# Will this change to a Trainium2 kernel pass its check?

The kernel runs 3 model parts in a row (mamba780, stable3, mt5d) on the 8 cores of one Trainium2 chip. It is written with Tile and Bass and kept as a source tree under src/, which a build step joins into one file. The check builds it, runs it in the instruction-level simulator with the race detector on, and compares the outputs with a reference. The source before the change passes.

## The change

~~~diff
--- a/src/mt5d/add_out.py
+++ b/src/mt5d/add_out.py
@@ -14,6 +14,8 @@
         for r in range(8):
             last = nc.tensor.matmul(ps, every[:, c.T * r:c.T * r + c.T], weights[:, r, cols], start=False, stop=r == 7)
         done = pe.up(last)
+        if not half:
+            at.added = done
         count, engine, copy = (dve, nc.vector, nc.vector.tensor_copy) if half else (act, nc.scalar, nc.scalar.copy)
         engine.wait_ge(pe.sem, done)
         ready.append((count.sem, count.up(copy(total[:, cols], ps))))
--- a/src/schedule.py
+++ b/src/schedule.py
@@ -23,12 +23,12 @@
     nc = g.nc
     with g.section("mamba in"):
         at.x = g.stream.vectors("m_x", nc.scalar, [(m.x, m.x[:], ins["mamba780_x"][:, :])])
-        at.w_pair = g.stream.vectors("m_pair", nc.scalar, m_load.pair(m, ins))
         at.early = g.stream.vectors("m_early", nc.scalar, m_load.early(m, ins))
         at.rows = g.stream.vectors("rows", nc.scalar, g.vectors.loads)
         at.pid = nc.sync.partition_id()
+        at.late = g.stream.vectors("m_late", nc.sync, m_load.late(m, ins, at.pid))
+        at.w_pair = g.stream.vectors("m_pair", nc.sync, m_load.pair(m, ins))
         m_load.gate(g, m, ins, at)
-        at.late = g.stream.vectors("m_late", nc.sync, m_load.late(m, ins, at.pid))
         m_load.weights(g, m, ins, at, at.pid)
         s_load.cache(g, s.k, ins["stable3_k_past"], range(1))
         g.stream.vectors("s_vectors", nc.sync, s_load.vectors(s, ins))
@@ -56,6 +56,9 @@
         switch(g, LOG_EXP)
     x.deal(m.every[:].bitcast(INT32), m.mine[:].bitcast(INT32), "R p S c -> S p R c")
     with g.section("turn a"):
+        s_load.head_weights(g, s, ins, at.pid)
+        s_load.rest_weights(g, s, ins, at.pid)
+        t_load.heads(g, ins, at.pid, ("w_q", "w_k", "w_v"), (t.wq, t.wk, t.wv))
         turns.turn("ADADADADADADAD")
     with g.section("mamba out"):
         finish.finish(g, m, at)
@@ -81,9 +84,7 @@
         v_loads = s_load.cache(g, s.v, ins["stable3_v_past"], range(8))
         nc.sync.wait_ge(*own)
         nc.sync.wait_ge(g.pe.sem, at.h_read)
-        v_loads += s_load.cache(g, s.v, ins["stable3_v_past"], range(8, 11))
-        s_load.head_weights(g, s, ins, at.pid)
-        v_loads += s_load.cache(g, s.v, ins["stable3_v_past"], range(11, 12))
+        v_loads += s_load.cache(g, s.v, ins["stable3_v_past"], range(8, 12))
         values.clear(g, s, at)
         project.turn(g, s, at, 0)
         queries.queries(g, s, at)
@@ -106,17 +107,9 @@
         softmax.weights(g, s, at, 2)
         nc.sync.wait_ge(g.pe.sem, at.scored)
         t_load.rows(g, ins, "mem", t.mem)
+        t_load.heads(g, ins, at.pid, ("w_ck", "w_cv", "w_cq"), (t.wck, t.wcv, t.wcq))
         for n in range(sc.THIRDS):
             values.values(g, s, at, v_loads, n)
-        nc.sync.wait_ge(g.pe.sem, g.pe.n)
-        g.stream.flight = 4
-        for names, tiles in ((("w_q", "w_k", "w_v"), (t.wq, t.wk, t.wv)), (("w_ck", "w_cv", "w_cq"), (t.wck, t.wcv, t.wcq))):
-            t_load.heads(g, ins, at.pid, names, tiles)
-        t_load.out_weights(g, ins, "w_o", t.wo)
-        s_load.rest_weights(g, s, ins, at.pid)
-        t_load.out_weights(g, ins, "w_co", t.wco)
-        for name, tile in (("w_gate", t.wg), ("w_up", t.wu), ("w_down", t.wd)):
-            t_load.rows(g, ins, name, tile)
         values.new_weights(g, s, at)
         values.finish(g, s, at)
     x.gather(s.every[:, :32 * sc.B].rearrange("p (r h b) -> p r h b", r=8, h=sc.HEADS), s.mix[:], "R p h b -> S p R h b")
@@ -137,6 +130,8 @@
     every1, every2 = (e[:].rearrange("p (r t) -> p r t", r=8) for e in (t.every1, t.every2))
     with g.section("own attention"):
         t_norm.norm(g, t, at, t.x, 0)
+        nc.sync.wait_ge(g.pe.sem, g.pe.n)
+        t_load.out_weights(g, ins, "w_o", t.wo)
         own_attention.projections(g, t, at)
         own_attention.scores(g, t, at)
         src.values()
@@ -147,6 +142,10 @@
     mid, tail = slice(0, sc.MID_OUT), slice(sc.MID_OUT, sc.REST_OUT)
     with g.section("cross attention"):
         halves = add_out.add_out(g, t, at, t.every1, t.wo, t.x, t.x1)
+        nc.sync.wait_ge(g.pe.sem, at.added)
+        t_load.out_weights(g, ins, "w_co", t.wco)
+        for name, tile in (("w_gate", t.wg), ("w_up", t.wu), ("w_down", t.wd)):
+            t_load.rows(g, ins, name, tile)
         t_norm.norm(g, t, at, t.x1, 1, halves)
         q = t_norm.project(g, t, at, t.wcq, 3)
         t_norm.spread(g, t, at)
@@ -160,12 +159,10 @@
     with g.section("cross out"):
         done = out.multiply(g, s, s.wo_rest, 7, tail)
         halves = add_out.add_out(g, t, at, t.every2, t.wco, t.x1, t.x2)
-        for half in halves:
-            nc.sync.wait_ge(*half)
-        g.stream.vectors("t_own", nc.sync, [(t.x2_own, t.x2_own[:], t.x2[:, bass.ds(at.pid * 96, 96)])], t.x2)
         out.add(g, s.y_rest, s.x_rest, 7, tail, done)
     x.gather(t.rests[:], s.y_rest[:], "R p c -> S p R c")
     with g.section("forward"):
+        g.stream.vectors("t_own", nc.sync, [(t.x2_own, t.x2_own[:], t.x2[:, bass.ds(at.pid * 96, 96)])], t.x2)
         t_norm.norm(g, t, at, t.x2, 2)
         switch(g, EXP_TANH)
         forward.hidden(g, t, at)
~~~

## Review

The diff moves many weight loads earlier or later and drops a wait on the tensor engine in "attention" and those on both halves of add_out. Which waits, sections and gathers stand in lines 1 to 80 of src/schedule.py before the change?

~~~text
$ cat -n src/schedule.py | sed -n '1,80p'
1	from types import SimpleNamespace
2	from concourse import mybir
3	import concourse.bass as bass
4	from src.common import consts
5	from src.common.clock import warm
6	from src.common.tables import EXP_TANH, LOG_EXP, switch
7	from src.mamba780 import conv, decay, finish, gate, links, mix
8	from src.mamba780 import load as m_load
9	from src.mamba780 import norm as m_norm
10	from src.mt5d import add_out, cross_attention, forward, own_attention, prepare, source
11	from src.mt5d import load as t_load
12	from src.mt5d import norm as t_norm
13	from src.stable3 import config as sc
14	from src.stable3 import keys, masks, out, project, queries, scores, softmax, values
15	from src.stable3 import load as s_load
16	from src.stable3 import norm as s_norm
17	Engine = mybir.EngineType
18	ORDERED = {Engine.PE, Engine.Activation, Engine.DVE, Engine.Pool}
19	INT32 = mybir.dt.int32
20	def by_core(columns):
21	    return columns.rearrange("t (r c) -> t r c", r=8)
22	def mamba(g, m, s, t, at, x, ins, outs, turns):
23	    nc = g.nc
24	    with g.section("mamba in"):
25	        at.x = g.stream.vectors("m_x", nc.scalar, [(m.x, m.x[:], ins["mamba780_x"][:, :])])
26	        at.w_pair = g.stream.vectors("m_pair", nc.scalar, m_load.pair(m, ins))
27	        at.early = g.stream.vectors("m_early", nc.scalar, m_load.early(m, ins))
28	        at.rows = g.stream.vectors("rows", nc.scalar, g.vectors.loads)
29	        at.pid = nc.sync.partition_id()
30	        m_load.gate(g, m, ins, at)
31	        at.late = g.stream.vectors("m_late", nc.sync, m_load.late(m, ins, at.pid))
32	        m_load.weights(g, m, ins, at, at.pid)
33	        s_load.cache(g, s.k, ins["stable3_k_past"], range(1))
34	        g.stream.vectors("s_vectors", nc.sync, s_load.vectors(s, ins))
35	        s_load.cache(g, s.k, ins["stable3_k_past"], range(1, 12))
36	        switch(g, LOG_EXP)
37	        at.ready = consts.build(g)
38	        at.cleared = links.clear(g, m)
39	        queries.clear(g, s)
40	        masks.masks(g, s, at)
41	        conv.diagonals(g, m, at, range(3, 5), at.early, 7)
42	        m_norm.norm(g, m, at)
43	        decay.steps(g, m, at)
44	        switch(g, EXP_TANH)
45	        conv.diagonals(g, m, at, range(0, 3), at.late, 6)
46	        at.pair = conv.conv(g, m, at, m.w_pair, at.w_pair, (3, 2), (4, 5))
47	        decay.fade(g, m, at)
48	        at.vectors = g.vectors.turn(g, at.rows, 7)
49	        gate.gate(g, m, at)
50	        links.links(g, m, at)
51	        conv.skips(g, m, at)
52	        at.val = conv.conv(g, m, at, m.w_val, at.w_val, (0, 3), (6, 7))
53	        links.weighted(g, m, at)
54	        mix.mix(g, m, at)
55	        mix.parts(g, m, at)
56	        switch(g, LOG_EXP)
57	    x.deal(m.every[:].bitcast(INT32), m.mine[:].bitcast(INT32), "R p S c -> S p R c")
58	    with g.section("turn a"):
59	        turns.turn("ADADADADADADAD")
60	    with g.section("mamba out"):
61	        finish.finish(g, m, at)
62	    x.gather(m.y0[:], m.y[:], "R p c -> S p R c")
63	    nc.gpsimd.dma_start(out=by_core(outs[0][:, :]), in_=m.y0[:])
64	    with g.section("turn b"):
65	        turns.turn("ADADADA")
66	def stable(g, m, s, t, at, x, ins, outs, turns):
67	    nc = g.nc
68	    with g.section("attention"):
69	        own = s_load.residual(g, s, m.y0, nc.gpsimd.partition_id())
70	        s_norm.stats(g, s, at, m.y0)
71	        nc.sync.wait_ge(g.dve.sem, at.arrived)
72	        weights = s_load.projections(g, s, ins)
73	        turns.turn("DA")
74	        s_norm.norm(g, s, at, m.y0)
75	        turns.turn("ADA")
76	        project.project(g, s, at, range(0, 1), weights)
77	        turns.turn("DA")
78	        project.project(g, s, at, range(1, 2), weights)
79	        turns.turn("DA")
80	        project.project(g, s, at, range(2, 5), weights)
~~~

Lines 24 to 65 showed the loads of section "mamba in" and that head_weights, rest_weights and the w_q heads would now be issued in "turn a", before finish and the y0 gather. In src/schedule.py from line 160 on, how do the sections "cross out" and "forward" use t_own and x2?

~~~text
$ cat -n src/schedule.py | sed -n '160,239p'
160	    with g.section("cross out"):
161	        done = out.multiply(g, s, s.wo_rest, 7, tail)
162	        halves = add_out.add_out(g, t, at, t.every2, t.wco, t.x1, t.x2)
163	        for half in halves:
164	            nc.sync.wait_ge(*half)
165	        g.stream.vectors("t_own", nc.sync, [(t.x2_own, t.x2_own[:], t.x2[:, bass.ds(at.pid * 96, 96)])], t.x2)
166	        out.add(g, s.y_rest, s.x_rest, 7, tail, done)
167	    x.gather(t.rests[:], s.y_rest[:], "R p c -> S p R c")
168	    with g.section("forward"):
169	        t_norm.norm(g, t, at, t.x2, 2)
170	        switch(g, EXP_TANH)
171	        forward.hidden(g, t, at)
172	        t_norm.spread(g, t, at)
173	        forward.activate(g, t, at)
174	        forward.parts(g, t, at)
175	    x.deal(t.every3[:], t.parts[:], "R p S c -> S p R c")
176	    nc.sync.dma_start(out=by_core(outs[1][:, :768]), in_=t.x[:])
177	    nc.sync.dma_start(out=by_core(outs[1][:, 768:1536]), in_=t.rests[:, :, :sc.MID_OUT])
178	    nc.sync.dma_start(out=by_core(outs[1][:, 1536:]), in_=t.rests[:, :, sc.MID_OUT:])
179	    with g.section("last"):
180	        forward.finish(g, t)
181	    x.gather(t.last[:], t.y[:], "R p c -> S p R c")
182	    nc.sync.dma_start(out=by_core(outs[2][:, :]), in_=t.last[:])
183	def run(g, m, s, t, x, ins, outs):
184	    at = SimpleNamespace(pb={}, st={}, diag={}, powers={}, qb={})
185	    m.g_o = g.vectors.add(ins["mamba780_g_o"])
186	    t.gains = [g.vectors.add(ins["mt5d_" + name]) for name in ("g_a", "g_c", "g_m")]
187	    turns = keys.Keys(g, s)
188	    mamba(g, m, s, t, at, x, ins, outs, turns)
189	    src = stable(g, m, s, t, at, x, ins, outs, turns)
190	    decoder(g, s, t, at, x, ins, outs, src)
~~~

Lines 163 to 165 held the waits on both halves before t_own; the change drops them. In which files of src are memory placement and the stream defined?

~~~text
$ wc -l src/*
    1 src/NAME
  206 src/build.py
   31 src/common/arena.py
    9 src/common/clock.py
   29 src/common/consts.py
   12 src/common/exchange.py
    9 src/common/memory.py
    6 src/common/norms.py
   33 src/common/section.py
   28 src/common/stream.py
    3 src/common/tables.py
   22 src/common/vectors.py
   33 src/main.py
   10 src/mamba780/config.py
   58 src/mamba780/conv.py
   36 src/mamba780/decay.py
   19 src/mamba780/finish.py
   21 src/mamba780/gate.py
   35 src/mamba780/links.py
   28 src/mamba780/load.py
   41 src/mamba780/mix.py
   34 src/mamba780/norm.py
   35 src/mamba780/plan.py
   21 src/mt5d/add_out.py
   13 src/mt5d/config.py
   59 src/mt5d/cross_attention.py
   50 src/mt5d/forward.py
   19 src/mt5d/load.py
   57 src/mt5d/norm.py
   60 src/mt5d/own_attention.py
   36 src/mt5d/plan.py
   12 src/mt5d/prepare.py
   44 src/mt5d/source.py
  190 src/schedule.py
   27 src/stable3/config.py
   33 src/stable3/keys.py
   39 src/stable3/load.py
   18 src/stable3/masks.py
   44 src/stable3/norm.py
   14 src/stable3/out.py
   42 src/stable3/plan.py
   47 src/stable3/project.py
   25 src/stable3/queries.py
   29 src/stable3/scores.py
   41 src/stable3/softmax.py
   48 src/stable3/values.py
 1707 total
~~~

In src/common/stream.py, which engine issues a load and what waits does it make?

~~~text
$ cat -n src/common/stream.py | sed -n '1,28p'
1	DEPTH = 8
2	class Stream:
3	    def __init__(self, tc):
4	        self.tc, self.nc = tc, tc.nc
5	        self.ring = [tc.alloc_semaphore(f"load{i}") for i in range(DEPTH)]
6	        self.counts, self.issued, self.done = [0] * DEPTH, 0, None
7	        self.flight = DEPTH
8	    def enter(self, done):
9	        self.counts, self.done = [0] * DEPTH, done
10	    def load(self, tensor, out, source):
11	        slot = self.issued % DEPTH
12	        sem = self.ring[slot]
13	        if self.counts[slot]:
14	            self.nc.sync.wait_ge(sem, self.counts[slot])
15	        before = (self.issued - self.flight) % DEPTH
16	        if self.flight < DEPTH and self.counts[before]:
17	            self.nc.sync.wait_ge(self.ring[before], self.counts[before])
18	        self.nc.sync.dma_start(out=out, in_=source).then_inc(sem, 16)
19	        self.issued += 1
20	        self.counts[slot] += 16
21	        self.done[(sem, self.counts[slot])] = [tensor[:]]
22	        return sem, self.counts[slot]
23	    def vectors(self, name, engine, loads, *sources):
24	        sem, count = self.tc.alloc_semaphore(name), 16 * len(loads)
25	        for _, out, source in loads:
26	            engine.dma_start(out=out, in_=source).then_inc(sem, 16)
27	        self.done[(sem, count)] = [t[:] for t in {id(t): t for t in [*sources, *(t for t, _, _ in loads)]}.values()]
28	        return sem, count
~~~

By src/mt5d/plan.py, in which regions do wq, wk, wv, wck, wcv, wcq, wo, wco, wg, wu, wd and x2_own lie?

~~~text
$ cat -n src/mt5d/plan.py | sed -n '1,36p'
1	from src.common.arena import BF16, F32
2	from src.mt5d import config as c
3	class Plan:
4	    def __init__(self, r, spare, gaps):
5	        def take(region, name, shape, dtype):
6	            setattr(self, name, region.take("t_" + name, shape, dtype))
7	        for region, names in zip(gaps, (("wq", "wk"), ("wv", "wck", "wcv"), ("wcq",))):
8	            for name in names:
9	                take(region, name, [128, c.KT, c.OWN if name.endswith("v") else c.QK], BF16)
10	        keys, values = r.keys.again(), r.values.again()
11	        for name, shape in (
12	            ("mem", [128, c.MT, c.D]), ("wo", [c.OWN, 8, c.D]), ("wco", [c.OWN, 8, c.D]),
13	            ("wg", [128, c.KT, c.HID]), ("wu", [128, c.KT, c.HID]), ("wd", [128, c.HT, c.D]),
14	            ("x", [c.T, 8, c.OWN]), ("every1", [c.OWN, 8 * c.T]), ("every2", [c.OWN, 8 * c.T]),
15	            ("every3", [c.T, 8, c.OWN]), ("last", [c.T, 8, c.OWN]), ("rests", [c.T, 8, 224]),
16	        ):
17	            take(keys, name, shape, BF16)
18	        for name, shape in (
19	            ("qt", [128, 2, c.T]),
20	            ("v", [c.T, 2, c.OWN]),
21	            ("cv", [128, c.MT, 2, c.OWN]),
22	            ("hide", [c.T, 2, c.T]),
23	        ):
24	            take(spare, name, shape, BF16)
25	        for name, shape, dtype in (
26	            ("junk", [c.T, c.D], BF16), ("ssq", [c.T, 1], F32), ("log", [c.T, 1], F32), ("rstd", [c.T, 1], F32), ("rdiag", [c.T, c.T], F32),
27	            ("rb", [128, c.T], F32), ("xt", [128, c.KT, c.T], BF16), ("kt", [128, c.T], BF16),
28	            ("top", [c.T, 2], F32), ("tops", [c.T, 4], F32), ("bias", [c.T, 2], F32), ("total", [c.T, 2], F32), ("totals", [c.T, 4], F32), ("inverse", [c.T, 2], F32),
29	            ("e", [c.T, 2, c.T], BF16), ("p", [c.T, 2, c.T], BF16), ("pt", [c.T, 2 * c.T], BF16), ("mix", [c.OWN, c.T], BF16),
30	            ("mt", [128, c.KT, c.MEM], BF16), ("ckt", [128, c.MEM], BF16), ("ce", [c.T, 2, c.MEM], BF16), ("cp", [c.T, 2, c.MEM], BF16),
31	            ("cpt", [128, 2, c.MT * c.T], BF16), ("cmix", [c.OWN, c.T], BF16),
32	            ("x1", [c.T, c.D], BF16), ("x2", [c.T, c.D], BF16), ("x2_own", [c.T, c.OWN], BF16),
33	            ("gate", [128, c.HT, c.T], F32), ("act", [128, c.HT, c.T], F32), ("up", [128, c.HT, c.T], F32), ("hid", [128, c.HT, c.T], BF16),
34	            ("parts", [c.T, 8, c.OWN], BF16), ("y", [c.T, c.OWN], BF16),
35	        ):
36	            take(values, name, shape, dtype)
~~~

By src/stable3/plan.py, in which regions do wo_head, wo_rest, k, v and the score tiles lie?

~~~text
$ cat -n src/stable3/plan.py | sed -n '1,42p'
1	from src.common.arena import BF16, F32
2	from src.stable3 import config as c
3	class Plan:
4	    def __init__(self, r):
5	        def take(region, name, shape, dtype):
6	            tensor = region.take("s_" + name, shape, dtype)
7	            setattr(self, name, tensor)
8	        keys, values, first, second, third = (x.again() for x in (r.keys, r.values, r.first, r.second, r.third))
9	        self.k = [keys.take(f"s_k{i}", [128, c.IN_TILE * c.ROW], BF16) for i in range(c.PAIRS // c.IN_TILE)]
10	        self.v = [values.take(f"s_v{i}", [128, c.IN_TILE * c.ROW], BF16) for i in range(c.PAIRS // c.IN_TILE)]
11	        self.w = [third.take(f"s_w{i}", [128, 3, c.GROUP, c.OWN], BF16) for i in range(c.KT // c.GROUP)]
12	        take(first, "wo_head", [c.HEAD, 32, c.HEAD_OUT], BF16)
13	        take(first, "wo_rest", [c.HEAD, 32, c.REST_OUT], BF16)
14	        take(r.values.again(49920), "h", [128, c.D], BF16)
15	        take(second, "every", [c.HEAD, 32 * c.B + 32], BF16)
16	        for name, shape, dtype in (
17	            ("gb", [128, 2, c.KT], BF16), ("gain", [128, 2, c.KT], F32), ("turn", [c.B, 2, 2 * c.ROT], BF16),
18	            ("sums", [128, 3], F32), ("weights", [128, 3], F32), ("mean", [128, 1], F32), ("sq", [128, 2], F32), ("var", [128, 1], F32),
19	            ("log", [128, 1], F32), ("rstd", [128, 1], F32),
20	            ("ht", [128, c.KT, c.B], BF16), ("q", [c.B, c.HEADS, 2 * c.PAD + c.HEAD], BF16), ("k_new", [c.B, c.HEADS, c.HEAD], BF16), ("straight", [c.B, 2, c.HEADS, 2 * c.ROT], F32), ("swap", [c.B, 2, c.HEADS, 2, c.ROT], F32),
21	            ("v_new", [c.B, c.OWN], BF16), ("s_new", [c.B, c.HEADS], F32),
22	            ("new", [128, c.THIRDS], F32), ("top", [128, c.THIRDS], F32), ("shift_by", [128, c.THIRDS], F32), ("total", [128, c.THIRDS], F32),
23	            ("p_new", [128, c.THIRDS], F32), ("inverse", [128, c.THIRDS], F32),
24	            ("by_seq", [c.B, 2, 16], F32),
25	            ("third", [c.B, c.THIRDS], F32),
26	            ("by_pair", [128, 16, 2], F32),
27	            ("by_head", [128, 2, 2], F32),
28	            ("by_side", [128, 2], F32),
29	            ("x_head", [c.B, c.HEAD_OUT], BF16), ("x_rest", [c.B, c.REST_OUT], BF16),
30	        ):
31	            take(r.rest, name, shape, dtype)
32	        work = r.third.again()
33	        for name, shape, dtype in (
34	            ("product", [c.B, c.HEADS, c.HEAD], F32), ("s_spread", [c.B, 2, 2, 16, 2], F32), ("qb", [128, 12, c.HEADS, c.B], BF16),
35	            ("mask", [128, c.LOW, 2, 16], F32), ("st", [128, c.THIRDS, c.SPAN], F32), ("e", [128, c.THIRDS, c.SPAN], BF16), ("p", [128, c.THIRDS, c.SPAN], BF16),
36	            ("pb", [128, c.THIRDS, c.LOW, c.IN_THIRD, 2 * c.HEADS], BF16), ("p_spread", [128, c.THIRDS, 32], F32),
37	            ("new_diag", [c.B, c.HEADS, c.B], BF16), ("mix", [c.HEAD, c.HEADS, c.B], BF16),
38	            ("y_head", [c.B, c.HEAD_OUT], BF16), ("y_rest", [c.B, c.REST_OUT], BF16),
39	        ):
40	            take(work, name, shape, dtype)
41	        self.spare = work
42	        self.gaps = [second, first, r.rest]
~~~

The moved loads of "turn a" come before mamba's finish. By src/mamba780/plan.py, which mamba tiles lie in which regions?

~~~text
$ cat -n src/mamba780/plan.py | sed -n '1,35p'
1	from src.common.arena import BF16, F32
2	from src.mamba780 import config as c
3	class Plan:
4	    def __init__(self, r):
5	        self.tensors = []
6	        work = r.values.again()
7	        def take(region, name, shape, dtype):
8	            tensor = region.take("m_" + name, shape, dtype, self.tensors)
9	            setattr(self, name, tensor)
10	        first, second = r.first.again(), r.second.again()
11	        take(first, "w_pair", [128, c.KT, 256], BF16)
12	        take(first, "w_val", [128, c.KT, c.OWN], BF16)
13	        take(first, "w_z", [128, c.KT, c.OWN], BF16)
14	        take(second, "w_o", [128, c.TILES, c.D], BF16)
15	        for name, shape, dtype in (
16	            ("x", [128, c.D], BF16), ("x_own", [128, c.OUT], BF16), ("w_dt", [128, c.KT, c.HEADS], BF16),
17	            ("g_a", [128, c.KT], BF16), ("skip", [128, c.HEADS], BF16),
18	            ("dt_bias", [128, c.HEADS], BF16), ("a_log", [128, c.HEADS], BF16), ("taps", [c.TAPS, 5 * 128], BF16),
19	            ("xt", [128, c.KT, 128], BF16), ("junk", [128, c.D], BF16), ("ssq", [128, 1], F32), ("rstd", [128, 1], F32),
20	            ("log", [128, 1], F32), ("rdiag", [128, 128], F32), ("rb", [128, 128], F32),
21	            ("z", [128, c.HEADS], F32), ("z_abs", [128, c.HEADS], F32), ("z_exp", [128, c.HEADS], F32), ("z_log", [128, c.HEADS], F32),
22	            ("dt", [128, c.HEADS], F32), ("ea", [128, c.HEADS], F32), ("adt", [128, c.HEADS], F32),
23	            ("adt_up", [128, c.HEADS, 128], F32), ("fade", [128, c.HEADS, 128], BF16),
24	            ("taps_t", [128, 5 * c.TAPS], F32), ("tap_diag", [128, 5, c.TAPS, 128], BF16), ("skip_diag", [128, c.TILES, 128], BF16),
25	            ("wide", [128, 5, 3 + 128], BF16), ("tanh", [128, 5, 128], F32), ("ut", [128, 5, 128], BF16),
26	            ("gm", [128, 128], BF16), ("link", [128, c.HEADS, 128], BF16), ("vd", [128, c.HEADS, 128], BF16),
27	            ("gate", [128, c.TILES, 128], F32), ("gate_tanh", [128, c.TILES, 128], F32), ("sg", [128, c.TILES, 128], F32),
28	            ("sgo", [128, c.TILES, 128], F32), ("m", [128, c.TILES, 128], BF16), ("mg", [128, c.TILES, 128], BF16),
29	            ("m2", [128, c.TILES, 128], BF16), ("mine", [128, 8, c.PART], BF16),
30	            ("sq", [128, 1], F32), ("sq_log", [128, 1], F32), ("r2", [128, 1], F32), ("y", [128, c.OUT], BF16),
31	        ):
32	            take(work, name, shape, dtype)
33	        inbox = r.values.again(55040)
34	        take(inbox, "every", [128, 8, c.PART], BF16)
35	        take(inbox, "y0", [128, 8, c.OUT], BF16)
~~~

The plans showed that region first holds mamba's w_pair, w_val and w_z, later wo_head, wo_rest, wv, wck and wcv, and that region second holds mamba's w_o, later s_every, wq and wk. By src/common/section.py, does the stream count restart at a section?

~~~text
$ cat -n src/common/section.py | sed -n '1,33p'
1	class Count:
2	    def __init__(self, tc, name):
3	        self.sem, self.n = tc.alloc_semaphore(name), 0
4	    def up(self, instruction):
5	        instruction.then_inc(self.sem, 1)
6	        self.n += 1
7	        return self.n
8	class Program:
9	    def __init__(self, tc, arena, consts, vectors, stream):
10	        self.tc, self.nc, self.arena, self.consts, self.vectors, self.stream = tc, tc.nc, arena, consts, vectors, stream
11	        self.pe, self.act, self.dve, self.pool = (Count(tc, n) for n in ("pe", "act", "dve", "pool"))
12	        self.open = None
13	    def section(self, name):
14	        return Section(self, name)
15	    def finished(self, *tensors):
16	        for count in (self.pe, self.act, self.dve, self.pool):
17	            if count.n:
18	                self.open.done.setdefault((count.sem, count.n), []).extend(t[:] for t in tensors)
19	class Section:
20	    def __init__(self, program, name):
21	        self.program, self.done = program, {}
22	        self.guard = program.tc.tile_critical(name=name, done=self.done)
23	    def __enter__(self):
24	        p = self.program
25	        for count in (p.pe, p.act, p.dve, p.pool):
26	            count.n = 0
27	        p.open = self
28	        p.stream.enter(self.done)
29	        self.guard.__enter__()
30	        return self
31	    def __exit__(self, *error):
32	        self.program.open = None
33	        return self.guard.__exit__(*error)
~~~

The lines showed that a section restarts the pe, act, dve and pool counts and the stream's counts and gives Tile a done map. In the lines of src/mamba780 with w_o, w_val, w_z, w_pair, at.late, at.early or at.pair, who reads them last?

~~~text
$ grep -rnE 'w_o\b|w_val|w_z|w_pair|at\.(late|early|pair)\b|finished|stream|x_own' src/mamba780
src/mamba780/mix.py:21:    g.finished(p.skip_diag, p.ut, p.vd, p.link, p.mg, p.m, p.m2, p.sg, p.sgo, g.arena.pairs[2])
src/mamba780/mix.py:24:    nc.tensor.wait_ge(*at.w_o)
src/mamba780/mix.py:29:            last = nc.tensor.matmul(ps, p.mg[:, m, :], p.w_o[:, m, 2 * c.OUT * i:2 * c.OUT * (i + 1)], start=m == 0, stop=m == c.TILES - 1)
src/mamba780/mix.py:41:    g.finished(p.w_o, p.mg, p.m2, p.mine, k.ones, *g.arena.pairs[:3])
src/mamba780/norm.py:16:            nc.vector.wait_ge(*at.early)
src/mamba780/norm.py:34:    g.finished(p.x, p.xt, p.g_a, p.junk, p.ssq, p.log, p.rstd, p.rdiag, p.rb, k.ident, k.ident32, k.ones32, k.eps5, *g.arena.pairs[:2])
src/mamba780/decay.py:27:    g.finished(p.xt, p.w_dt, p.z, p.z_abs, p.z_exp, p.z_log, p.dt, p.ea, p.adt, p.adt_up, p.rstd, p.dt_bias, p.a_log, k.upto32, g.arena.pairs[1])
src/mamba780/decay.py:36:    g.finished(p.adt_up, p.fade, k.after32, g.arena.pairs[0])
src/mamba780/links.py:9:    g.finished(p.wide, p.vd)
src/mamba780/links.py:14:    nc.tensor.wait_ge(dve.sem, at.pair)
src/mamba780/links.py:21:    g.finished(p.ut, p.gm, p.fade, p.link, k.upto32, g.arena.pairs[1])
src/mamba780/links.py:35:    g.finished(p.ut, p.vd, p.dt, k.ident, g.arena.pairs[1])
src/mamba780/gate.py:8:    nc.tensor.wait_ge(*at.w_z)
src/mamba780/gate.py:11:            last = nc.tensor.matmul(ps[:, m, :], p.w_z[:, kt, 128 * m:128 * m + 128], p.xt[:, kt, :], start=kt == 0, stop=kt == c.KT - 1)
src/mamba780/gate.py:21:    g.finished(p.w_z, p.xt, p.gate, p.gate_tanh, p.sg, p.sgo, g.vectors.columns, p.rb, g.arena.pairs[1])
src/mamba780/plan.py:11:        take(first, "w_pair", [128, c.KT, 256], BF16)
src/mamba780/plan.py:12:        take(first, "w_val", [128, c.KT, c.OWN], BF16)
src/mamba780/plan.py:13:        take(first, "w_z", [128, c.KT, c.OWN], BF16)
src/mamba780/plan.py:14:        take(second, "w_o", [128, c.TILES, c.D], BF16)
src/mamba780/plan.py:16:            ("x", [128, c.D], BF16), ("x_own", [128, c.OUT], BF16), ("w_dt", [128, c.KT, c.HEADS], BF16),
src/mamba780/conv.py:24:    g.finished(p.taps, p.taps_t, p.tap_diag, k.ident, g.arena.pairs[bank // 2])
src/mamba780/conv.py:27:    nc.vector.wait_ge(*at.late)
src/mamba780/conv.py:31:    g.finished(p.skip, p.skip_diag, k.ident)
src/mamba780/conv.py:57:    g.finished(p.ut, p.tanh, p.wide, p.tap_diag, p.rb, p.xt, weights, g.arena.pairs[banks[0] // 2], g.arena.pairs[banks[1] // 2])
src/mamba780/finish.py:18:    dve.up(nc.vector.scalar_tensor_tensor(p.y[:], ps, p.r2[:], p.x_own[:], Alu.mult, Alu.add))
src/mamba780/finish.py:19:    g.finished(p.every, p.sq, p.sq_log, p.r2, p.y, p.x_own, k.ident, k.eps5, g.arena.pairs[0])
src/mamba780/load.py:16:    return [(p.w_pair, p.w_pair[:], get(ins, "w_u").rearrange("(p k) c -> p k c", k=c.KT)[:, :, c.INNER:])]
src/mamba780/load.py:21:        (p.x_own, p.x_own[:], get(ins, "x")[:, bass.ds(pid * c.OUT, c.OUT)]),
src/mamba780/load.py:24:    at.w_z = g.stream.load(p.w_z, p.w_z[:], ins["mamba780_w_z"].rearrange("(p k) c -> p k c", k=c.KT))
src/mamba780/load.py:27:    at.w_val = g.stream.load(p.w_val, p.w_val[:], u[:, :, bass.ds(pid * c.OWN, c.OWN)])
src/mamba780/load.py:28:    at.w_o = g.stream.load(p.w_o, p.w_o[:], ins["mamba780_w_o"].rearrange("(j p) c -> p j c", p=128))
~~~

The lines showed finished covering w_pair and w_val as weights, w_z and w_o. Where in docs does the rule for done stand?

~~~text
$ grep -rnE 'done=|tile_critical' docs
(library or docs, not printed)
~~~

Does a reader of x2_own in src/mt5d stand in section "forward" itself, where the moved t_own load now runs?

~~~text
$ grep -rnE 'x2_own|p\.wo\b|p\.wco|p\.w[qkv]\b|p\.wc[kvq]|p\.w[gud]\b|g\.finished|\.mem\b' src/mt5d
src/mt5d/norm.py:29:    g.finished(x, p.junk, p.ssq, p.log, p.rstd, p.xt, g.vectors.columns, p.rdiag, k.ident, k.ident32, k.eps6, g.arena.pairs[0])
src/mt5d/norm.py:37:    g.finished(p.rdiag, p.rb, k.ones32, g.arena.pairs[1])
src/mt5d/norm.py:47:    g.finished(weights, p.xt, g.arena.pairs[bank // 2])
src/mt5d/norm.py:57:    g.finished(p.qt, p.rb, g.arena.pairs[bank // 2])
src/mt5d/add_out.py:20:    g.finished(every, weights, x, total, k.ident, g.arena.pairs[2])
src/mt5d/source.py:15:                last = nc.tensor.transpose(ps[:, 128 * m:128 * m + 128], p.mem[:, m, 128 * kt:128 * kt + 128], g.consts.ident[:])
src/mt5d/source.py:21:        g.finished(p.mem, p.mt, g.consts.ident, g.arena.pairs[3])
src/mt5d/source.py:28:            last = nc.tensor.matmul(ps, p.wck[:, kt, :], p.mt[:, kt, cols], start=kt == 0, stop=kt == c.KT - 1)
src/mt5d/source.py:32:        g.finished(p.mt, p.wck, p.ckt, g.arena.pairs[0])
src/mt5d/source.py:39:                last = nc.tensor.matmul(ps[:, m, :], p.mt[:, kt, 128 * m:128 * m + 128], p.wcv[:, kt, :], start=kt == 0, stop=kt == c.KT - 1)
src/mt5d/source.py:44:        g.finished(p.mt, p.wcv, p.cv, g.arena.pairs[0])
src/mt5d/own_attention.py:8:    q = project(g, p, at, p.wq, 3)
src/mt5d/own_attention.py:9:    keys = project(g, p, at, p.wk, 4)
src/mt5d/own_attention.py:12:        last = nc.tensor.matmul(ps, p.xt[:, kt, :], p.wv[:, kt, :], start=kt == 0, stop=kt == c.KT - 1)
src/mt5d/own_attention.py:22:    g.finished(p.wq, p.wk, p.wv, p.xt, p.qt, p.kt, p.v, p.rb, p.rstd, *g.arena.pairs[1:3])
src/mt5d/own_attention.py:38:    g.finished(p.hide, p.qt, p.kt, p.top, p.bias, p.e, p.total, k.ident, g.arena.pairs[3])
src/mt5d/own_attention.py:60:    g.finished(p.e, p.total, p.inverse, p.p, p.pt, p.v, p.mix, k.ident, g.arena.pairs[1], g.arena.pairs[3])
src/mt5d/plan.py:32:            ("x1", [c.T, c.D], BF16), ("x2", [c.T, c.D], BF16), ("x2_own", [c.T, c.OWN], BF16),
src/mt5d/prepare.py:12:    g.finished(p.qt, p.v, p.cv, p.hide)
src/mt5d/forward.py:8:    for weights, bank in ((p.wg, 3), (p.wu, 6)):
src/mt5d/forward.py:14:    g.finished(p.wg, p.wu, p.xt, g.arena.pairs[1], g.arena.pairs[3])
src/mt5d/forward.py:28:    g.finished(p.gate, p.up, p.act, p.hid, p.rb, g.arena.pairs[1], g.arena.pairs[3])
src/mt5d/forward.py:35:            last = nc.tensor.matmul(ps, p.hid[:, m, :], p.wd[:, m, c.HALF * half:c.HALF * (half + 1)], start=m == 0, stop=m == c.HT - 1)
src/mt5d/forward.py:40:    g.finished(p.hid, p.wd, p.parts, g.arena.pairs[2])
src/mt5d/forward.py:44:    nc.tensor.matmul(ps, k.ident[:c.T, :c.T], p.x2_own[:], start=True, stop=False)
src/mt5d/forward.py:50:    g.finished(p.x2_own, p.every3, p.y, k.ident, g.arena.pairs[0])
src/mt5d/cross_attention.py:14:    g.finished(p.qt, p.ckt, *g.arena.pairs[2:])
src/mt5d/cross_attention.py:38:    g.finished(p.tops, p.bias, p.ce, p.cp, p.total, p.totals, p.inverse, *g.arena.pairs[2:])
src/mt5d/cross_attention.py:59:    g.finished(p.cp, p.cpt, p.cv, p.cmix, k.ident, *g.arena.pairs[:2])
~~~

The grep showed x2_own read at forward.py line 44, and the docs pointed to 02-tile.md lines 118 to 160; add_out lists total. By lines 133 to 166 of that page, what does a section wait for at entry, and for which memory?

~~~text
$ cat -n docs/trainium-docs/programming-models/02-tile.md | sed -n '133,166p'
(library or docs, not printed)
~~~

The docs lines, for sections with done=, showed that Tile makes an instruction of a body wait for what came before the section on its own tensors, that aliases (different names placed on shared bytes by alloc_sbuf_tensor_at) are ordered at the edges of a body, and that a listed semaphore's entry count is added to the body's own wait_ge. What does the check report for the changed kernel?

## Verdict

1. The change moves w_pair to nc.sync and late, already there, ahead of m_load.gate, moves wo_head, wo_rest, wq, wk, wv to "turn a", defers wo, wco, wg, wu, wd, drops flight 4 and moves t_own to "forward".
2. Aliases: wq and wk lie after s_every in region second, which holds m.w_o. wo_head, wo_rest and wv lie in region first, which holds w_pair, w_val, w_z. Their readers are listed by finished (conv.py 57, gate.py 21, mix.py 41); by 02-tile.md 153-154, with done= Tile orders accesses to aliases (different names placed on shared bytes by alloc_sbuf_tensor_at) at the edges of a body. Before, a wait on g.pe.n stood before wq, wk, wv and wo_rest.
3. x2_own: waits on both halves are gone, but x2 is written in the earlier section and listed at add_out.py 20; t_own lists x2 too, and forward.py 44 runs in "last".
4. Counts: ring slots wait before reuse; with done=, Tile adds a listed semaphore's entry count to the body's own wait_ge and holds an increment back while the previous section has not reached its count (line 157).
5. Late keeps its ticket (conv.py 27).

Forecast: passes.

## The check

~~~text
tile_stack_mamba780_stable3_mt5d.py: 43 modules, 1538 lines
Relative error of output 0 in the simulator: 3.768e-03
Relative error of output 1 in the simulator: 4.822e-03
Relative error of output 2 in the simulator: 7.794e-03
1 passed
~~~

## What the pass rests on

The check printed 1 passed with relative errors of 3.768e-03, 4.822e-03 and 7.794e-03. The changed t_own has no wait of its own and now opens section "forward". Which lines of the changed schedule.py stand between the write of x2 in add_out and that transfer?

~~~text
$ cat -n src/schedule.py | sed -n '140,174p'
140	    with g.section("clock a"):
141	        warm(g, 7, 13)
142	    mid, tail = slice(0, sc.MID_OUT), slice(sc.MID_OUT, sc.REST_OUT)
143	    with g.section("cross attention"):
144	        halves = add_out.add_out(g, t, at, t.every1, t.wo, t.x, t.x1)
145	        nc.sync.wait_ge(g.pe.sem, at.added)
146	        t_load.out_weights(g, ins, "w_co", t.wco)
147	        for name, tile in (("w_gate", t.wg), ("w_up", t.wu), ("w_down", t.wd)):
148	            t_load.rows(g, ins, name, tile)
149	        t_norm.norm(g, t, at, t.x1, 1, halves)
150	        q = t_norm.project(g, t, at, t.wcq, 3)
151	        t_norm.spread(g, t, at)
152	        t_norm.queries(g, t, at, q, 3)
153	        cross_attention.scores(g, t, at)
154	        done = out.multiply(g, s, s.wo_rest, 2, mid)
155	        cross_attention.softmax(g, t, at)
156	        cross_attention.mix(g, t, at)
157	        out.add(g, s.y_rest, s.x_rest, 2, mid, done)
158	    x.gather(every2, t.cmix[:], "R p t -> S p R t")
159	    with g.section("cross out"):
160	        done = out.multiply(g, s, s.wo_rest, 7, tail)
161	        halves = add_out.add_out(g, t, at, t.every2, t.wco, t.x1, t.x2)
162	        out.add(g, s.y_rest, s.x_rest, 7, tail, done)
163	    x.gather(t.rests[:], s.y_rest[:], "R p c -> S p R c")
164	    with g.section("forward"):
165	        g.stream.vectors("t_own", nc.sync, [(t.x2_own, t.x2_own[:], t.x2[:, bass.ds(at.pid * 96, 96)])], t.x2)
166	        t_norm.norm(g, t, at, t.x2, 2)
167	        switch(g, EXP_TANH)
168	        forward.hidden(g, t, at)
169	        t_norm.spread(g, t, at)
170	        forward.activate(g, t, at)
171	        forward.parts(g, t, at)
172	    x.deal(t.every3[:], t.parts[:], "R p S c -> S p R c")
173	    nc.sync.dma_start(out=by_core(outs[1][:, :768]), in_=t.x[:])
174	    nc.sync.dma_start(out=by_core(outs[1][:, 768:1536]), in_=t.rests[:, :, :sc.MID_OUT])
~~~

Lines 159 to 165 showed that the edge between "cross out" and "forward" stands between the copies into x2 and the t_own transfer, with no wait written there. What does the check report if that transfer stands inside "cross out" again without the two waits on the halves?

The safety of t_own rests on its place in a later section. Per 02-tile.md, with done= and true values listed, later code that depends on an earlier body's access to a listed tile waits for its value, but the order among one body's own instructions is left to the kernel. With the transfer right behind add_out in "cross out", nc.sync has no wait on the scalar and vector copies that fill x2, so the transfer should read x2 before they run. Those bytes were likely last written through another tensor of region values, so the kernel should fail with a bad read of t_x2.

~~~diff
--- a/src/schedule.py
+++ b/src/schedule.py
@@ -159,10 +159,10 @@
     with g.section("cross out"):
         done = out.multiply(g, s, s.wo_rest, 7, tail)
         halves = add_out.add_out(g, t, at, t.every2, t.wco, t.x1, t.x2)
+        g.stream.vectors("t_own", nc.sync, [(t.x2_own, t.x2_own[:], t.x2[:, bass.ds(at.pid * 96, 96)])], t.x2)
         out.add(g, s.y_rest, s.x_rest, 7, tail, done)
     x.gather(t.rests[:], s.y_rest[:], "R p c -> S p R c")
     with g.section("forward"):
-        g.stream.vectors("t_own", nc.sync, [(t.x2_own, t.x2_own[:], t.x2[:, bass.ds(at.pid * 96, 96)])], t.x2)
         t_norm.norm(g, t, at, t.x2, 2)
         switch(g, EXP_TANH)
         forward.hidden(g, t, at)
~~~

Bad read: the t_own transfer on nc.sync likely reads t_x2 before the two copies of add_out fill it, and the simulator likely reports bytes potentially conflicting with another tensor's write, or uninitialized bytes.

~~~text
tile_stack_mamba780_stable3_mt5d.py: 43 modules, 1538 lines
E   concourse.bass_interp.WorkerFailure: Worker process crashed during simulation: 1 (exit code 1), 2 (exit code 1), 3 (exit code 1), 4 (exit code 1), 5 (exit code 1), 6 (exit code 1), 7 (exit code 1), 8 (exit code 1)
E   Worker 1 raised RuntimeError: Attempt to read data for sbuf tensor timed_kernel/t_x2_266 (id: 179) accessed memory that's potentially conflicting with
E     - timed_kernel/s_v2_163 (debug: Some(OpDebugInfo(OpDebugInfoData { op_name: None, tensorizer_id: None, filename: Some("tile_stack_mamba780_stable3_mt5d.py"), lineno: Some(30), bass_funcname: Some("common_arena__Region.take"), kernel_name: Some("test_tile_stack_mamba780_stable3_mt5d:timed_kernel"), 
E    [len(self.mem_ids) = 186]
E   caused by RuntimeError: in instruction I-2789: OpDebugInfo(OpDebugInfoData { op_name: None, tensorizer_id: None, filename: Some("tile_stack_mamba780_stable3_mt5d.py"), lineno: Some(148), bass_funcname: Some("common_stream__Stream.vectors"), kernel_name: Some("test_tile_stack_mamba780_stable3_mt5d:timed_kernel"), 
E   (The other workers' errors are in this exception's `raised`, and on stderr.)
1 failed
~~~

## Why

The change moves t_own, the nc.sync transfer that reads x2, from section "cross out" to "forward" and drops its waits on both halves. add_out.py fills x2 by a scalar and a vector copy and lists it through g.finished, which feeds the done= map of section.py. By 02-tile.md, where done= lists true values, Tile delays later code that depends on a body's use of a listed tile; order inside a body is left to the kernel. The try moved only t_own back, without waits: worker 1 then read t_x2 bytes potentially conflicting with s_v2. No run separates the section edge from out.add and the gather between, or tests the moved weight loads singly. In these runs t_own in the section of the x2 copies held with both waits and failed without them; in the next section it held without them.

Read before the verdict: src/schedule.py:1-80, src/schedule.py:160-239, src/common/stream.py:1-28, src/mt5d/plan.py:1-36, src/stable3/plan.py:1-42, src/mamba780/plan.py:1-35, src/common/section.py:1-33, docs/trainium-docs/programming-models/02-tile.md:133-166.
